# Will this change to a Trainium2 kernel pass its check?

The kernel runs 3 model parts in a row (pe, gru, lumina) on the 8 cores of one Trainium2 chip. It is written with Tile and Bass and kept as a source tree under src/, which a build step joins into one file. The check builds it, runs it in the instruction-level simulator with the race detector on, and compares the outputs with a reference. The source before the change passes.

## The change

~~~diff
--- a/src/gru/section.py
+++ b/src/gru/section.py
@@ -10,7 +10,7 @@
 BIASES = ((), (), (), (0, 1), (2, 3), (4,))
 def section(tc, a, t, k, ins, stream, tk):
     nc = tc.nc
-    s = Sems(tc, "g", own="ho yg yl yu lw fs dw fin", pe="pb pr pz pn pl pu dn fm bt yr", act="r z n da rl rp yc", dve="dv h t1 t2 zh on hb hm fy y st fi fo hr rs lf")
+    s = Sems(tc, "g", own="ho yg pl yu fs dw fin", pe="pb pr pz pn pu dn fm bt yr", act="r z n da rl rp yc", dve="dv h t1 t2 zh on hb hm fy y st fi fo hr rs lf lw yl")
     done = {}
     a.used.clear()
     with tc.tile_critical(name="gru", done=done):
@@ -71,11 +71,14 @@
         s.dn.up(mlp.spread_e(nc, a, t, stream, tk))
         s.dn.wait(nc.scalar, len(FREES) + 1)
         mlp.store_scale(nc, a, t, s)
+        s.fs.wait(nc.sync, 1)
+        for part in (1, 2):
+            tk["lw_o"] += l_load.w_o(nc, t, ins, stream, part)
         fold.second_half(nc, t, s, stream, tk, range(3, 6))
         s.bt.wait(nc.vector, 1)
         s.fs.up(fold.store(nc, a, t))
         mlp.finish_e(nc, a, t, s)
-        early = [(s.yg, ["y_g"]), (s.ho, ["hn_own"]), (s.yl, [0]), (s.yu, ["gyl", 1]), (s.lw, ["lwqkv"]), (s.fs, ["lbias", "lbv", "lwraw"]), (s.dw, ["w_down", "lw_oa"])]
+        early = [(s.yg, ["y_g"]), (s.ho, ["hn_own"]), (s.yu, ["gyl", 0, 1]), (s.fs, ["lwqkv", "lbias", "lbv", "lwraw"]), (s.dw, ["w_down"])]
         close(nc, a, s, done, "dve act pe pool", early)
 def loads(nc, t, s, ins, stream, tk):
     sp = nc.sync
--- a/src/lumina/load.py
+++ b/src/lumina/load.py
@@ -22,13 +22,14 @@
     k["lg"] += [stream.load(sp, t["lgp"][:, 64 * j : 64 * j + 64], ins[f"lumina_g_{x}n"][:].partition_broadcast(1)) for j, x in enumerate("qk")]
     k["lcs"] = [x for j, name in enumerate(("lumina_cos", "lumina_sin")) for x in rope.load(stream, sp, ins[name], t["lcs"], j, ((0, 2),))]
     return k
-def mlp_down(nc, t, ins, stream):
+def mlp_down(nc, t, ins, stream, half):
     w = ins["lumina_w_down"].rearrange("(r p m) n -> p r (m n)", r=8, m=4)
     out = t["lw_down"][:, :, :].rearrange("p (r m) n -> p r (m n)", r=8)
-    return {"lw_down": [stream.load(nc.sync, out[:, 4 * i : 4 * i + 4, :], w[:, 4 * i : 4 * i + 4, :]) for i in range(2)]}
+    four = slice(4 * half, 4 * half + 4)
+    return stream.load(nc.sync, out[:, four, :], w[:, four, :])
 def own_mod5(nc, t, every, pid):
     flat = every.rearrange("r o f -> (r o f)")[5 * c.D : 6 * c.D].unsqueeze(0)
-    nc.sync.dma_start(out=t["lm5row"][:, :], in_=flat[:, bass.ds(pid * 192, 192)])
+    nc.sync.dma_start(out=t["lm5row"][:, :], in_=flat[:, bass.ds(pid % 4 * 384, 384)])
 def gate_up(nc, t, ins, stream, i):
     name, m = ("gate", "up")[i % 2], i // 2
     w = ins["lumina_w_" + name].rearrange("(p c) n -> p c n", c=c.K)
@@ -36,8 +37,8 @@
 def w_o(nc, t, ins, stream, part):
     w = ins["lumina_w_o"].rearrange("(s d) n -> d s n", d=192)
     if part < 2:
-        return [stream.load(nc.sync, t["lw_oa"][:, i, :], w[0:128, i, :], max_dma_last_dim=SHORT) for i in range(4 * part, 4 * part + 4)]
-    return [stream.load((nc.sync, nc.gpsimd)[odd], t["lw_ob"][64 * odd : 64 * odd + 64, :, :], w[128:192, odd::2, :]) for odd in range(2)]
+        return [stream.load(nc.sync, t[f"lw_o{part}"][:, i, :], w[0:128, 4 * part + i, :], max_dma_last_dim=SHORT) for i in range(4)]
+    return [stream.load((nc.sync, nc.scalar)[odd], t["lw_ob"][64 * odd : 64 * odd + 64, :, :], w[128:192, odd::2, :]) for odd in range(2)]
 def rows(nc, t, every, stream):
     flat = every.rearrange("r o f -> (r o f)")[2 * c.D : 5 * c.D]
     return {"mod_rows": [stream.load(nc.sync, t["lmods"][:, 0:3, :], flat.rearrange("(j g f) -> g j f", j=3, g=4))]}
--- a/src/lumina/mlp.py
+++ b/src/lumina/mlp.py
@@ -3,15 +3,16 @@
 from src.lumina import config as c
 AF = mybir.ActivationFunctionType
 ALU = mybir.AluOpType
-PIECES = range(8)
+CHUNKS, STEPS = range(4), range(8)
+OUT, HALF = 384, 192
 def wires(tc):
     left = tc.alloc_semaphore("hid_left")
-    return [Wire(tc, f"hid{j}", left) for j in PIECES]
+    return [Wire(tc, f"hid{m}", left) for m in CHUNKS]
 def hidden(nc, a, t, s, stream, tk, k):
     if k == 0:
         for ticket in tk["lw_gu"]:
             stream.need(nc.tensor, ticket)
-    u, m = k // 4, k % 4
+    m, u = k // 2, k % 2
     s.sg.wait(nc.tensor, k - 1)
     s.hd.wait(nc.tensor, k - 1)
     for i, name in enumerate(("lw_gate", "lw_up")):
@@ -19,32 +20,34 @@
         for ch in range(c.K):
             last = nc.tensor.matmul(out, lhsT=t[name][:, ch, m::4], rhs=t["lh2_all"][:, :, ch, 16 * u : 16 * u + 16], start=ch == 0, stop=ch == c.K - 1)
         s.pg.up(last)
-def gate(t, k):
-    return t["lsg"][:, k % 4, 128 * (k // 4) : 128 * (k // 4) + 128]
 def silu(nc, a, t, s, k):
     s.pg.wait(nc.scalar, 2 * k + 1)
-    s.sg.up(nc.scalar.activation(gate(t, k), a.bank(2 * (k % 2), 128), AF.Silu))
+    s.sg.up(nc.scalar.activation(t["lsg"][:, k, :], a.bank(2 * (k % 2), 128), AF.Silu))
 def multiply(nc, a, t, s, k):
+    m, u = k // 2, k % 2
     s.sg.wait(nc.vector, k + 1)
     s.pg.wait(nc.vector, 2 * k + 2)
-    s.hd.up(nc.vector.tensor_tensor(out=t["lhid"][:, k, :], in0=a.bank(2 * (k % 2) + 1, 128), in1=gate(t, k), op=ALU.mult))
-def send(nc, t, s, wire, k):
-    s.hd.wait(nc.gpsimd, k + 1)
-    wire.put(nc, t["lhid_all"][:, k, :, :], t["lhid"][:, k, :], repeat="R p f -> S p R f")
-def down(nc, a, t, s, stream, tk, wire, k):
+    four = lambda x: x.unsqueeze(1).broadcast_to([128, 4, 128])
+    s.hd.up(nc.vector.tensor_tensor(out=t["lhid"][:, m, 4 * u : 4 * u + 4, :], in0=four(a.bank(2 * (k % 2) + 1, 128)), in1=four(t["lsg"][:, k, :]), op=ALU.mult))
+def send(nc, t, s, wire, m):
+    s.hd.wait(nc.gpsimd, 2 * m + 2)
+    wire.put(nc, t["lhid_all"][:, m, :, :], t["lhid"][:, m, :, :], rearrange="R p S f -> S p R f")
+def down(nc, a, t, s, stream, tk, wire, m):
     for ticket in tk["lw_down"]:
         stream.need(nc.tensor, ticket)
     wire.need(nc.tensor)
-    m = k % 4
-    for r in range(8):
-        last = nc.tensor.matmul(a.bank(4 + k // 4, 192), lhsT=t["lhid_all"][:, k, r, :], rhs=t["lw_down"][:, 4 * r + m, :], start=m + r == 0, stop=m + r == 10)
-    if m == 3:
-        s.pd.up(last)
-def finish(nc, a, t, s, u, x):
+    parts = ((0, OUT),) if m < 3 else ((0, HALF), (HALF, HALF))
+    for at, w in parts:
+        for r in range(8):
+            last = nc.tensor.matmul(a.bank(4, w, at=at), lhsT=t["lhid_all"][:, m, r, :], rhs=t["lw_down"][:, 4 * r + m, at : at + w], start=m + r == 0, stop=m + r == 10, skip_group_check=True)
+        if m == 3:
+            s.pd.up(last)
+def finish(nc, a, t, s, x):
     v = nc.vector
-    s.pd.wait(v, s.pd.count())
-    if u == 0:
-        x.need(v)
-    s.yt.wait(v, s.yt.up(v.tensor_tensor(out=t["lyt"][:, :], in0=a.bank(4 + u, 192), in1=t["lm5"][:, :], op=ALU.mult)))
-    s.y.up(v.tensor_tensor(out=t[f"ly{u}"][:, :], in0=t["lx_all"][:, u, :], in1=t["lyt"][:, :], op=ALU.add))
+    x.need(v)
+    for h in range(2):
+        cols = slice(HALF * h, HALF * h + HALF)
+        s.pd.wait(v, h + 1)
+        s.yt.wait(v, s.yt.up(v.tensor_tensor(out=t["lyt"][:, cols], in0=a.bank(4, HALF, at=HALF * h), in1=t["lm5"][:, cols], op=ALU.mult)))
+        s.y.up(v.tensor_tensor(out=t["ly"][:, cols], in0=t["lx_all"][:, cols], in1=t["lyt"][:, cols], op=ALU.add))
 
--- a/src/lumina/mod.py
+++ b/src/lumina/mod.py
@@ -54,7 +54,7 @@
     s.mr.up(nc.scalar.copy(t[f"mod{2 + i}"][:, :], a.bank(5 + i, c.W)))
 def spread_own(nc, a, t, s):
     s.m1.wait(nc.tensor, 1)
-    s.mp.up(nc.tensor.matmul(a.bank(6, 192), lhsT=t["lone"][:, :], rhs=t["lm5row"][:, :], start=True, stop=True))
+    s.mp.up(nc.tensor.matmul(a.bank(6, c.W), lhsT=t["lone"][:, :], rhs=t["lm5row"][:, :], start=True, stop=True))
     s.mp.wait(nc.scalar, s.mp.count())
-    s.mr.up(nc.scalar.copy(t["lm5"][:, :], a.bank(6, 192)))
+    s.mr.up(nc.scalar.copy(t["lm5"][:, :], a.bank(6, c.W)))
 
--- a/src/lumina/out.py
+++ b/src/lumina/out.py
@@ -1,11 +1,11 @@
 from src.common.first import to_first
-from src.lumina import config as c
-HALF, COLS = c.D // 2, c.D // 8
-def send(tc, t, u, body):
-    out = t[f"lout{u}"]
-    to_first(tc, [(lambda rank: out[:, COLS * rank : COLS * rank + COLS], t[f"ly{u}"][:, :])], [out[:, :]], f"y2_{u}", body)
-def store(nc, t, out, u, here):
+from src.lumina.mlp import OUT
+def send(tc, t, body):
+    outs = t["lout0"], t["lout1"]
+    place = lambda rank: outs[rank // 4][:, OUT * (rank % 4) : OUT * (rank % 4) + OUT]
+    to_first(tc, [(place, t["ly"][:, :])], [x[:, :] for x in outs], "y2", body)
+def store(nc, t, out, here):
     rows = out.rearrange("(n p) d -> p n d", n=2)
-    nc.sync.dma_start(out=rows[:, u, 0:HALF], in_=t[f"lout{u}"][:, 0:HALF], cond=here[0])
-    nc.scalar.dma_start(out=rows[:, u, HALF:], in_=t[f"lout{u}"][:, HALF:], cond=here[1])
+    for u, queue in enumerate((nc.sync, nc.scalar)):
+        queue.dma_start(out=rows[:, u, :], in_=t[f"lout{u}"][:, :], cond=here[u])
 
--- a/src/lumina/plan.py
+++ b/src/lumina/plan.py
@@ -26,16 +26,21 @@
     "lwqkv": ("D", 31744, (128, 6, 576), BF),
 }
 PLAN = {
-    "lw_oa": ("A", 0, (128, 8, 1536), BF),
-    "lw_ob": ("A", 24576, (128, 4, 1536), BF),
+    "lw_o0": ("A", 0, (128, 4, 1536), BF),
+    "lw_o1": ("B", 27648, (128, 4, 1536), BF),
+    "lw_ob": ("B", 39936, (128, 4, 1536), BF),
     "lw_gate": ("B", 0, (128, 12, 512), BF),
     "lw_up": ("B", 12288, (128, 12, 512), BF),
-    "lw_down": ("A", 36864, (128, 32, 192), BF),
-    "lxs": ("A", 49152, (32, 8, 192), F32),
-    "lout1": ("A", 55296, (128, 1536), BF),
+    "lw_down": ("A", 36864, (128, 32, 384), BF),
+    "lout1": ("A", 61440, (128, 1536), BF),
     "lmods": ("C", 0, (4, 4, 384), F32),
     "lgroup": ("C", 6144, (4, 128), F32),
     "lone": ("C", 6656, (1, 128), F32),
+    "lm5row": ("C", 7168, (1, 384), F32),
+    "lrb": ("C", 8704, (128, 4, 32), BF),
+    "lperm": ("C", 8960, (128, 128), F32),
+    "lxs": ("C", 9472, (128, 384), F32),
+    "lyt": ("C", 11008, (128, 384), F32),
     "mod2": ("D", 4096, (128, 384), F32),
     "mod3": ("D", 5632, (128, 384), F32),
     "mod4": ("D", 7168, (128, 384), F32),
@@ -59,21 +64,17 @@
     "lnmT": ("A", 54432, (128, 256), BF),
     "lrc": ("A", 54944, (128, 3, 256), F32),
     "lsend": ("A", 58016, (128, 8, 2, 32), BF),
-    "lrecv": ("B", 43008, (128, 8, 2, 32), BF),
-    "lrb": ("A", 60064, (128, 4, 32), BF),
-    "lmodh": ("B", 27648, (128, 384), F32),
-    "lh2": ("B", 29184, (128, 384), BF),
-    "lh2_own": ("B", 29952, (128, 12, 32), BF),
-    "lh2_all": ("B", 30720, (128, 8, 12, 32), BF),
-    "lsg": ("B", 36864, (128, 4, 256), F32),
-    "lhid": ("B", 40960, (128, 8, 128), BF),
-    "lhid_all": ("B", 44032, (128, 8, 8, 128), BF),
+    "lrecv": ("B", 52224, (128, 8, 2, 32), BF),
+    "lh2_all": ("A", 12288, (128, 8, 12, 32), BF),
+    "lsg": ("A", 18432, (128, 8, 128), F32),
+    "lhid": ("A", 22528, (128, 4, 8, 128), BF),
+    "lmodh": ("A", 30720, (128, 384), F32),
+    "lh2": ("A", 32256, (128, 384), BF),
+    "lh2_own": ("A", 33024, (128, 12, 32), BF),
+    "lhid_all": ("B", 44032, (128, 4, 8, 128), BF),
     "lout0": ("B", 60416, (128, 1536), BF),
-    "ly0": ("B", 63488, (128, 192), BF),
-    "ly1": ("B", 63872, (128, 192), BF),
-    "lyt": ("B", 64256, (128, 192), F32),
-    "lx_all": ("B", 24576, (128, 2, 192), F32),
-    "lm5": ("B", 26112, (128, 192), F32),
-    "lm5row": ("B", 26880, (1, 192), F32),
+    "ly": ("B", 63488, (128, 384), BF),
+    "lx_all": ("B", 24576, (128, 384), F32),
+    "lm5": ("B", 26112, (128, 384), F32),
 }
 
--- a/src/lumina/proj.py
+++ b/src/lumina/proj.py
@@ -12,7 +12,7 @@
         if i == 8:
             s.rb.wait(nc.tensor, 1)
         left = t["lrecv"][:, i, 0, :] if i < 8 else t["lrb"][:, i - 8, :]
-        w = t["lw_oa"][:, i, :] if i < 8 else t["lw_ob"][:, i - 8, :]
+        w = t[("lw_o0", "lw_o1", "lw_ob")[i // 4]][:, i % 4, :]
         for g in range(4):
             last = nc.tensor.matmul(a.bank(0, c.W, rows=slice(32 * g, 32 * g + 32)), lhsT=left, rhs=w[:, c.W * g : c.W * g + c.W], start=i == 0, stop=i == 11, skip_group_check=True)
     s.pj.up(last)
@@ -24,9 +24,13 @@
     s.xt.wait(v, 1)
     s.xm.up(v.tensor_tensor(out=t["lxm"][:, :], in0=t["gyl"][:, :], in1=t["lt32"][:, :], op=ALU.add))
     s.xm.wait(v, 1)
-def unfold(nc, t, s):
-    s.xm.wait(nc.scalar, 1)
-    s.rp.wait(nc.scalar, 1)
-    for g in range(4):
-        s.xs.up(nc.scalar.copy(t["lxs"][:, 2 * g : 2 * g + 2, :].rearrange("p s f -> p (s f)"), t["lxm"][32 * g : 32 * g + 32, :]))
+def permutation(nc, t, k, s):
+    cut = lambda x, pattern: x.rearrange(pattern, g=4, t=2)
+    s.pr.up(nc.vector.tensor_copy(cut(t["lperm"][:, :], "p (t g i) -> p t g i"), cut(k.ident32[:, :], "p (g t i) -> p t g i")))
+def deal(nc, a, t, s):
+    s.pr.wait(nc.tensor, 1)
+    s.xm.wait(nc.tensor, 1)
+    s.px.up(nc.tensor.matmul(a.bank(7, c.W), lhsT=t["lperm"][:, :], rhs=t["lxm"][:, :], start=True, stop=True))
+    s.px.wait(nc.scalar, 1)
+    s.xs.up(nc.scalar.copy(t["lxs"][:, :], a.bank(7, c.W)))
 
--- a/src/lumina/sections.py
+++ b/src/lumina/sections.py
@@ -9,8 +9,6 @@
     a.used.clear()
     with tc.tile_critical(name="lumina_attention", done=done):
         tk |= load.rows(nc, t, every, stream)
-        for part in (1, 2):
-            tk["lw_o"] += load.w_o(nc, t, ins, stream, part)
         rows.need(nc.tensor)
         for j in range(3):
             qkv.project(nc, a, t, s, j)
@@ -60,15 +58,16 @@
         close(nc, a, s, done, "act pe", [(s.yp, ["gyp"])])
 def project(tc, a, t, k, ins, stream, tk, heads):
     nc = tc.nc
-    s = Sems(tc, "lo", own="ho xs fin", pe="pj fm mp", act="rl rp mr", dve="rb m4 xt xm st fi fo hs hr m1")
+    s = Sems(tc, "lo", own="ho xs fin", pe="pj fm mp px", act="rl rp mr", dve="rb m4 xt xm st fi fo hs hr m1 pr")
     done = {}
     a.used.clear()
     with tc.tile_critical(name="lumina_projection", done=done):
         heads.need(nc.vector, nc.tensor)
         heads.need(nc.sync)
-        tk |= load.mlp_down(nc, t, ins, stream)
+        tk["lw_down"] = [load.mlp_down(nc, t, ins, stream, 0)]
         proj.pair_up(nc, t, s)
         s.m1.up(nc.vector.memset(t["lone"][:, :], 1.0))
+        proj.permutation(nc, t, k, s)
         proj.project(nc, a, t, s, stream, tk)
         proj.add(nc, a, t, s, stream, tk)
         ln.stats(nc, t, s, t["lxm"][:, :])
@@ -77,36 +76,26 @@
         ln.rstd(nc, t, k, s)
         ln.normalize_second(nc, t, s)
         ln.turn(nc, s, t["lh2_own"][:, :, :], t["lh2"][:, :])
-        proj.unfold(nc, t, s)
+        proj.deal(nc, a, t, s)
         mod.spread_own(nc, a, t, s)
         warm(nc, a, t, 8)
         close(nc, a, s, done, "dve pe act", [(s.ho, ["lh2_own"]), (s.xs, ["lxs"])])
-def first_tile(tc, a, t, k, stream, tk, rows, pieces, x):
+def last(tc, a, t, k, ins, stream, tk, rows, chunks, x):
     nc = tc.nc
     s = Sems(tc, "lm", own="hd y fin", pe="pg pd", act="sg", dve="yt")
     done = {}
     a.used.clear()
-    with tc.tile_critical(name="lumina_mlp_0", done=done):
-        rows.need(nc.tensor)
-        for i in range(8):
+    with tc.tile_critical(name="lumina_mlp", done=done):
+        rows.need(nc.tensor, nc.sync)
+        tk["lw_down"].append(load.mlp_down(nc, t, ins, stream, 1))
+        for i in mlp.STEPS:
             mlp.hidden(nc, a, t, s, stream, tk, i)
             mlp.silu(nc, a, t, s, i)
             mlp.multiply(nc, a, t, s, i)
-        for j in mlp.PIECES:
-            mlp.send(nc, t, s, pieces[j], j)
-        for j in range(4):
-            mlp.down(nc, a, t, s, stream, tk, pieces[j], j)
-        mlp.finish(nc, a, t, s, 0, x)
-        done[(pieces[0].left, sum(wire.n for wire in pieces))] = []
-        close(nc, a, s, done, "dve act pe", [(s.y, ["ly0"])])
-def second_tile(tc, a, t, k, stream, tk, pieces, x):
-    nc = tc.nc
-    s = Sems(tc, "ln", own="y fin", pe="pd", dve="yt")
-    done = {}
-    a.used.clear()
-    with tc.tile_critical(name="lumina_mlp_1", done=done):
-        for j in range(4, 8):
-            mlp.down(nc, a, t, s, stream, tk, pieces[j], j)
-        mlp.finish(nc, a, t, s, 1, x)
-        close(nc, a, s, done, "dve pe", [(s.y, ["ly1"])])
+        for m in mlp.CHUNKS:
+            mlp.send(nc, t, s, chunks[m], m)
+            mlp.down(nc, a, t, s, stream, tk, chunks[m], m)
+        mlp.finish(nc, a, t, s, x)
+        done[(chunks[0].left, sum(wire.n for wire in chunks))] = []
+        close(nc, a, s, done, "dve act pe", [(s.y, ["ly"])])
 
--- a/src/main.py
+++ b/src/main.py
@@ -1,9 +1,9 @@
 from src.schedule import run
 MESH = ("core_a", "core_b", "hbm")
 def input_shard_spec():
-    cols = {n: (None, MESH) for n in ("pe_w_q", "pe_w_k", "pe_w_v", "lumina_w_mod", "lumina_w_q", "lumina_w_k", "lumina_w_v", "lumina_w_gate", "lumina_w_up", "lumina_w_down")}
+    cols = {n: (None, MESH) for n in ("pe_w_q", "pe_w_k", "pe_w_v", "lumina_w_mod", "lumina_w_q", "lumina_w_k", "lumina_w_v", "lumina_w_gate", "lumina_w_up")}
     vecs = {n: (MESH,) for n in ("pe_b_q", "pe_b_k", "pe_b_v", "lumina_b_mod")}
-    return cols | vecs | {"gru_h0": (MESH, None)}
+    return cols | vecs | {"gru_h0": (MESH, None), "lumina_w_down": (None, MESH[1:])}
 def tile_stack_pe_gru_lumina_kernel(tc, ins, outs):
     run(tc, ins, outs)
 
--- a/src/schedule.py
+++ b/src/schedule.py
@@ -32,7 +32,7 @@
     tc.no_sync_barrier()
     stream = Stream(tc)
     rows, heads, rows2, x = (exchange.Wire(tc, n) for n in ("rows", "heads", "rows2", "x"))
-    pieces = mlp.wires(tc)
+    chunks = mlp.wires(tc)
     def before_mix():
         tk = front.section(tc, a, t, k, ins, stream)
         tc.no_sync_barrier()
@@ -70,14 +70,12 @@
     to_first(tc, gru_out.sends(t, y1), [y1[:, :]], "y1")
     tc.no_sync_barrier()
     sections.project(tc, a, t, k, ins, stream, tk, heads)
-    nc.sync.dma_start(out=outs[1][:, :], in_=y1[:, :], cond=pid == 0, max_dma_last_dim=2048)
     tc.no_sync_barrier()
     rows2.send(tc, (t["lh2_all"][:, :, :, :], t["lh2_own"][:, :, :]), repeat="R p q i -> S p R q i")
-    x.send(tc, *((t["lx_all"][:, u, :], t["lxs"][16 * u : 16 * u + 16, :, :]) for u in range(2)), rearrange="R j S f -> S (R j) f")
+    x.send(tc, (t["lx_all"][:, :], t["lxs"][:, :]), rearrange="R (S i) f -> S (R i) f")
     tc.no_sync_barrier()
-    l_out.send(tc, t, 0, lambda: sections.first_tile(tc, a, t, k, stream, tk, rows2, pieces, x))
+    l_out.send(tc, t, lambda: sections.last(tc, a, t, k, ins, stream, tk, rows2, chunks, x))
     tc.no_sync_barrier()
-    l_out.send(tc, t, 1, lambda: sections.second_tile(tc, a, t, k, stream, tk, pieces, x))
-    for u in range(2):
-        l_out.store(nc, t, outs[2], u, (pid == 0, pid_act == 0))
+    nc.sync.dma_start(out=outs[1][:, :], in_=y1[:, :], cond=pid == 0, max_dma_last_dim=2048)
+    l_out.store(nc, t, outs[2], (pid == 0, pid_act == 0))
 
~~~

## Review

The diff changes many entries of src/lumina/plan.py, among them lw_o1, lw_ob, lw_down, lh2_all, lsg, lhid, lxs, lperm, lyt and lm5row; lw_o1 and lperm are new, and lw_down keeps its offset and grows. Which tiles of src/lumina/plan.py, with which offsets and sizes, are placed in the arenas A, B, C and D before the change?

~~~text
$ cat -n src/lumina/plan.py | sed -n '1,80p'
1	from src.common.arena import BF, F32, I32
2	EARLY = {
3	    "w_mod": ("A", 0, (128, 12, 1152), BF),
4	    "modv": ("D", 14336, (65, 384), F32),
5	    "bmod": ("D", 64512, (65, 384), BF),
6	    "lvrow": ("D", 18688, (12, 128), BF),
7	    "condb": ("D", 18944, (128, 12), BF),
8	    "lwraw": ("C", 0, (128, 3, 12, 192), BF),
9	    "lgrow": ("C", 13824, (3, 128), BF),
10	    "lcs": ("C", 14080, (128, 2, 2, 32), BF),
11	    "lcsdup": ("C", 14336, (128, 2, 2, 128), BF),
12	    "modrow": ("D", 42112, (4, 768), F32),
13	    "cosL": ("C", 15872, (128, 256), BF),
14	    "sinL": ("D", 18944, (128, 256), BF),
15	    "scaleT": ("D", 15392, (128, 12), F32),
16	    "modb": ("D", 15680, (128, 12), BF),
17	    "lbias": ("D", 3904, (128, 16), F32),
18	    "lgv": ("D", 3968, (128, 4), F32),
19	    "lraw": ("D", 4000, (128, 12), F32),
20	    "lmv": ("D", 4064, (128, 4), F32),
21	    "lbv": ("D", 64512, (1, 192), BF),
22	    "lgp": ("D", 64256, (1, 128), BF),
23	    "lgs": ("D", 3008, (1, 4), BF),
24	    "lsb": ("D", 2944, (128, 4), F32),
25	    "lflag": ("D", 2976, (1, 1), I32),
26	    "lwqkv": ("D", 31744, (128, 6, 576), BF),
27	}
28	PLAN = {
29	    "lw_oa": ("A", 0, (128, 8, 1536), BF),
30	    "lw_ob": ("A", 24576, (128, 4, 1536), BF),
31	    "lw_gate": ("B", 0, (128, 12, 512), BF),
32	    "lw_up": ("B", 12288, (128, 12, 512), BF),
33	    "lw_down": ("A", 36864, (128, 32, 192), BF),
34	    "lxs": ("A", 49152, (32, 8, 192), F32),
35	    "lout1": ("A", 55296, (128, 1536), BF),
36	    "lmods": ("C", 0, (4, 4, 384), F32),
37	    "lgroup": ("C", 6144, (4, 128), F32),
38	    "lone": ("C", 6656, (1, 128), F32),
39	    "mod2": ("D", 4096, (128, 384), F32),
40	    "mod3": ("D", 5632, (128, 384), F32),
41	    "mod4": ("D", 7168, (128, 384), F32),
42	    "lt32": ("D", 10240, (128, 384), F32),
43	    "lxm": ("D", 11776, (128, 384), F32),
44	    "lh1": ("D", 15872, (128, 192), BF),
45	    "hn_own": ("D", 27520, (128, 6, 32), BF),
46	    "hn_all": ("D", 22528, (128, 8, 6, 32), BF),
47	    "hn2": ("A", 37248, (128, 6, 256), BF),
48	    "lqg": ("A", 40320, (128, 3, 256), BF),
49	    "lsq": ("A", 41856, (128, 3, 256), BF),
50	    "lq0": ("A", 43392, (128, 3, 256), BF),
51	    "lrs": ("A", 44928, (128, 3, 256), BF),
52	    "ltmp": ("A", 46464, (128, 3, 256), BF),
53	    "lrope": ("A", 48000, (128, 3, 256), BF),
54	    "lk2": ("A", 49536, (64, 256), BF),
55	    "lV": ("A", 50048, (128, 2, 320), BF),
56	    "lP": ("A", 51328, (128, 3, 2, 256), BF),
57	    "lln": ("A", 60416, (128, 768), F32),
58	    "lnmx": ("A", 54400, (128, 4), BF),
59	    "lnmT": ("A", 54432, (128, 256), BF),
60	    "lrc": ("A", 54944, (128, 3, 256), F32),
61	    "lsend": ("A", 58016, (128, 8, 2, 32), BF),
62	    "lrecv": ("B", 43008, (128, 8, 2, 32), BF),
63	    "lrb": ("A", 60064, (128, 4, 32), BF),
64	    "lmodh": ("B", 27648, (128, 384), F32),
65	    "lh2": ("B", 29184, (128, 384), BF),
66	    "lh2_own": ("B", 29952, (128, 12, 32), BF),
67	    "lh2_all": ("B", 30720, (128, 8, 12, 32), BF),
68	    "lsg": ("B", 36864, (128, 4, 256), F32),
69	    "lhid": ("B", 40960, (128, 8, 128), BF),
70	    "lhid_all": ("B", 44032, (128, 8, 8, 128), BF),
71	    "lout0": ("B", 60416, (128, 1536), BF),
72	    "ly0": ("B", 63488, (128, 192), BF),
73	    "ly1": ("B", 63872, (128, 192), BF),
74	    "lyt": ("B", 64256, (128, 192), F32),
75	    "lx_all": ("B", 24576, (128, 2, 192), F32),
76	    "lm5": ("B", 26112, (128, 192), F32),
77	    "lm5row": ("B", 26880, (1, 192), F32),
78	}
~~~

The result gave the old offsets. The diff puts lw_o1 and lw_ob at B 27648 to 52224, lh2_all, lsg and lhid at A 12288 to 30720. In src/lumina/sections.py the diff adds proj.deal on bank 7 ahead of mod.spread_own and warm. In which order do the sections after attention stand, and is warm imported there from a named file?

~~~text
$ cat -n src/lumina/sections.py | sed -n '1,80p'
1	from src.common.sems import Sems, close
2	from src.common.warm import warm
3	from src.gru import out as gru_out
4	from src.lumina import attention, ln, load, mlp, mod, proj, qkv
5	def attend(tc, a, t, k, ins, stream, tk, every, rows):
6	    nc = tc.nc
7	    s = Sems(tc, "la", own="sd fin", pe="pj pv ms st2 po mp", act="q0 lr rs ex ln rc mr", dve="h2 on vs sq qg tt ro gr")
8	    done = {}
9	    a.used.clear()
10	    with tc.tile_critical(name="lumina_attention", done=done):
11	        tk |= load.rows(nc, t, every, stream)
12	        for part in (1, 2):
13	            tk["lw_o"] += load.w_o(nc, t, ins, stream, part)
14	        rows.need(nc.tensor)
15	        for j in range(3):
16	            qkv.project(nc, a, t, s, j)
17	        qkv.means_and_turns(nc, a, t, k, s, (0, 1))
18	        qkv.values(nc, a, t, s, 0)
19	        qkv.means_and_turns(nc, a, t, k, s, (2,))
20	        qkv.values(nc, a, t, s, 1)
21	        for h in range(3):
22	            attention.scores(nc, a, t, s, h)
23	        for h in range(3):
24	            attention.weigh(nc, a, t, s, h)
25	        s.gr.wait(nc.tensor, 1)
26	        for i in range(3):
27	            mod.spread_rows(nc, a, t, s, stream, tk, i)
28	        for j in range(3):
29	            qkv.add_bias(nc, a, t, s, j)
30	        qkv.root(nc, a, t, k, s, (0, 1))
31	        qkv.root(nc, a, t, k, s, (2,))
32	        for i in range(2):
33	            attention.exponentials(nc, a, t, s, i)
34	        attention.invert(nc, a, t, s)
35	        for i in range(3):
36	            mod.store_rows(nc, a, t, s, i)
37	        s.gr.up(nc.vector.tensor_copy(t["lgroup"][:, :].rearrange("k (g m) -> k g m", g=4), k.ident32[0:4, 0:4].unsqueeze(2).broadcast_to([4, 4, 32])))
38	        s.on.up(nc.vector.memset(t["lV"][:, :, :], 1.0))
39	        nc.vector.memset(t["lsend"][0:64, :, 1, :], 0.0)
40	        s.on.wait(nc.vector, 1)
41	        rows.need(nc.vector)
42	        qkv.spread(nc, t, s)
43	        for j in range(3):
44	            qkv.scale_square(nc, t, s, j)
45	        qkv.turn(nc, a, t, s, (0, 1))
46	        qkv.turn(nc, a, t, s, (2,))
47	        for u in range(2):
48	            qkv.store_values(nc, a, t, s, u)
49	        attention.divide(nc, a, t, s)
50	        close(nc, a, s, done, "dve act pe", [(s.sd, ["lsend"])], [every])
51	def early_rows(tc, a, t, k, stream, tk):
52	    nc = tc.nc
53	    s = Sems(tc, "le", own="yp fin", pe="pe")
54	    done = {}
55	    a.used.clear()
56	    with tc.tile_critical(name="gru_early_rows", done=done):
57	        gru_out.early(nc, a, t, k, s, stream, tk)
58	        gru_out.store_early(nc, a, t, s)
59	        warm(nc, a, t, 6, 5)
60	        close(nc, a, s, done, "act pe", [(s.yp, ["gyp"])])
61	def project(tc, a, t, k, ins, stream, tk, heads):
62	    nc = tc.nc
63	    s = Sems(tc, "lo", own="ho xs fin", pe="pj fm mp", act="rl rp mr", dve="rb m4 xt xm st fi fo hs hr m1")
64	    done = {}
65	    a.used.clear()
66	    with tc.tile_critical(name="lumina_projection", done=done):
67	        heads.need(nc.vector, nc.tensor)
68	        heads.need(nc.sync)
69	        tk |= load.mlp_down(nc, t, ins, stream)
70	        proj.pair_up(nc, t, s)
71	        s.m1.up(nc.vector.memset(t["lone"][:, :], 1.0))
72	        proj.project(nc, a, t, s, stream, tk)
73	        proj.add(nc, a, t, s, stream, tk)
74	        ln.stats(nc, t, s, t["lxm"][:, :])
75	        ln.mix(nc, a, t, k, s, 2)
76	        ln.unmix(nc, a, t, s, 2)
77	        ln.rstd(nc, t, k, s)
78	        ln.normalize_second(nc, t, s)
79	        ln.turn(nc, s, t["lh2_own"][:, :, :], t["lh2"][:, :])
80	        proj.unfold(nc, t, s)
~~~

The section order is printed up to line 80 and warm comes from src.common.warm; its bank was not shown. In project, deal writes bank 7 ahead of spread_own and warm(nc, a, t, 8). Which bank does warm use, who else takes bank 7, and where does y1 come from, whose store the diff moves to the end?

~~~text
$ grep -rnE 'warm|def bank|a\.used|self\.used|y1\b|bank\(7|"y_g"|"gyl"|own_mod5|lm5row' src
src/pe/mlp.py:47:    out, ps = t["y_g"][:, 512 * half : 512 * half + 512], a.bank_bf(ROW_BANKS[half], 512, rows=slice(0, 96))
src/pe/front.py:3:from src.common.warm import warm
src/pe/front.py:11:        K3 x2 V2a x3 V2b k1 k2 s0 Q1a V3a s1 s2 w0 Q1b k3 s3 w1 V3b y1 q1 s4 w2 V4 w3 s5 w4 s6 w5 Q2a s7 s8 w6 Q2b
src/pe/front.py:16:         Y0 X1 x2 k0 x3 X2 q0 X3 Z0 k1 k2 k3 y1 q1 Y1 Z1 d0 y2 Y2 Z2 q2 d1 d2 d3 d4"""
src/pe/front.py:36:                warm(nc, a, t, i, 7)
src/pe/front.py:95:    a.used.clear()
src/pe/plan.py:65:    "y_g": ("D", 28672, (96, 1024), BF),
src/pe/attention.py:3:from src.common.warm import warm
src/pe/attention.py:84:    warm(nc, a, t, 7)
src/pe/attention.py:88:    warm(nc, a, t, 6)
src/pe/mlp_section.py:12:    a.used.clear()
src/pe/back.py:2:from src.common.warm import warm
src/pe/back.py:10:    a.used.clear()
src/pe/back.py:25:        warm(nc, a, t, 4, 0)
src/pe/out.py:7:    return [(lambda rank: rows[rank], t["y_g"][:, :])]
src/gru/section.py:15:    a.used.clear()
src/gru/section.py:78:        early = [(s.yg, ["y_g"]), (s.ho, ["hn_own"]), (s.yl, [0]), (s.yu, ["gyl", 1]), (s.lw, ["lwqkv"]), (s.fs, ["lbias", "lbv", "lwraw"]), (s.dw, ["w_down", "lw_oa"])]
src/gru/plan.py:27:    "gyl": ("D", 14336, (128, 384), BF),
src/gru/load.py:22:    return [stream.load(nc.sync, t["gx4"][32 * g : 32 * g + 32, :], t["y_g"][64:96, c.W * g : c.W * g + c.W]) for g in range(c.FOLD)]
src/gru/out.py:7:    return a.bank(7, HALVES[n][1], rows=slice(64 * n, 64 * n + 64))
src/gru/out.py:13:        pe.matmul(half(a, n), lhsT=k.ident[0:64, 0:64], rhs=t["y_g"][0:64, at : at + w], start=True, stop=False, skip_group_check=True)
src/gru/out.py:43:    s.yu.up(nc.scalar.copy(t["gyl"][:, :], a.bank(3, 2 * c.W)))
src/gru/out.py:60:        out.append((lambda rank, cols=cols: rows[rank, 4:6, :, cols], t["gyl"][32 * g : 32 * g + 32, :]))
src/schedule.py:49:    (y0_g, y0_e), y1 = pe_out.buffers(nc), gru_out.buffer(nc)
src/schedule.py:63:    l_load.own_mod5(nc, t, every, pid)
src/schedule.py:70:    to_first(tc, gru_out.sends(t, y1), [y1[:, :]], "y1")
src/schedule.py:73:    nc.sync.dma_start(out=outs[1][:, :], in_=y1[:, :], cond=pid == 0, max_dma_last_dim=2048)
src/common/warm.py:1:def warm(nc, a, t, n, bank=7, times=4):
src/common/arena.py:12:        self.used = used
src/common/arena.py:14:        self.used.add(name)
src/common/arena.py:23:        self.used = set()
src/common/arena.py:24:        self.t = Tensors(self.used)
src/common/arena.py:35:    def bank(self, i, cols=BANK, rows=slice(0, 128), at=0):
src/common/arena.py:38:        self.used.add(i // 2)
src/common/arena.py:40:    def bank_bf(self, i, cols=2 * BANK, rows=slice(0, 128), at=0):
src/common/arena.py:49:        names = [n for n in self.used if n not in but]
src/lumina/proj.py:25:    s.xm.up(v.tensor_tensor(out=t["lxm"][:, :], in0=t["gyl"][:, :], in1=t["lt32"][:, :], op=ALU.add))
src/lumina/sections.py:2:from src.common.warm import warm
src/lumina/sections.py:9:    a.used.clear()
src/lumina/sections.py:55:    a.used.clear()
(56 lines in all)
~~~

The grep showed warm with default bank 7 and src/gru/out.py line 7 on bank 7, and the diff puts deal on bank 7; operands and enforcement were not shown, and y1 comes from gru_out.buffer(nc). Does src/common/warm.py write bank 7 with a wait for earlier readers, and how long is the write?

~~~text
$ cat -n src/common/warm.py | sed -n '1,12p'
1	def warm(nc, a, t, n, bank=7, times=4):
2	    ones = t["ones"][:, :].unsqueeze(1).broadcast_to([128, times, 128])
3	    for _ in range(n):
4	        nc.tensor.matmul(a.bank(bank, 128 * times).rearrange("p (n c) -> p n c", n=times), lhsT=t["ones"][:, :], rhs=ones, start=True, stop=True)
~~~

The grep pointed to src/common/arena.py:12-49 for bank and used. Does bank 7 address its own PSUM bank, which columns does a call without at cover, and does the arena add any wait or only record names for the end of a section?

~~~text
$ cat -n src/common/arena.py | sed -n '1,60p'
1	from concourse import mybir
2	BF = mybir.dt.bfloat16
3	F32 = mybir.dt.float32
4	I32 = mybir.dt.int32
5	SIZE = {BF: 2, F32: 4, I32: 4}
6	REGIONS = {"A": (0, 65536), "B": (65536, 65536), "C": (131072, 16384), "D": (147456, 65344)}
7	TOTAL = 212800
8	BANK = 512
9	class Tensors(dict):
10	    def __init__(self, used):
11	        super().__init__()
12	        self.used = used
13	    def __getitem__(self, name):
14	        self.used.add(name)
15	        return super().__getitem__(name)
16	class Arena:
17	    def __init__(self, nc):
18	        self.nc = nc
19	        base = -(-nc.sbuf_base // 32) * 32
20	        self.slab = nc.alloc_sbuf_tensor("arena_slab", [128, TOTAL], mybir.dt.uint8)
21	        self.base = base
22	        self.pairs = [nc.alloc_psum_tensor(f"banks{2 * i}{2 * i + 1}", [128, 2 * BANK], F32) for i in range(4)]
23	        self.used = set()
24	        self.t = Tensors(self.used)
25	    def place(self, plan):
26	        for name, (region, offset, shape, dtype) in plan.items():
27	            start, room = REGIONS[region]
28	            size = SIZE[dtype]
29	            for n in shape[1:]:
30	                size *= n
31	            assert offset % 32 == 0 and offset + size <= room, (name, offset, size, room)
32	            assert name not in self.t, name
33	            self.t[name] = self.nc.alloc_sbuf_tensor_at(name, list(shape), dtype, offset=self.base + start + offset)
34	        return self.t
35	    def bank(self, i, cols=BANK, rows=slice(0, 128), at=0):
36	        start = BANK * (i % 2) + at
37	        assert start + cols <= 2 * BANK
38	        self.used.add(i // 2)
39	        return self.pairs[i // 2][rows, start : start + cols]
40	    def bank_bf(self, i, cols=2 * BANK, rows=slice(0, 128), at=0):
41	        return self.bank(i, cols // 2, rows, at // 2).bitcast(BF)
42	    def whole(self, *names):
43	        out = []
44	        for n in names:
45	            x = self.pairs[n] if isinstance(n, int) else dict.__getitem__(self.t, n)
46	            out.append(x[tuple(slice(None) for _ in x.shape)])
47	        return out
48	    def touched(self, *but):
49	        names = [n for n in self.used if n not in but]
50	        return self.whole(*sorted(names, key=str))
~~~

warm.py lines 1-4 write bank 7, 512 columns, with no wait; arena.py lines 35-39 check the range, record the pair and slice it, bank 7 from column 512 of pair 3. So deal's Scalar copy of bank 7 may lose to warm. Open too are lm5row over lwraw, the weights in B, y1, the changed sections and the semaphore counts. Does src/lumina/mod.py give TensorE a wait for that copy?

~~~text
$ cat -n src/lumina/mod.py | sed -n '28,62p'
28	        s.mv.up(nc.scalar.copy(t["modv"][row, :], a.bank(7, c.W, rows=row)))
29	def gather(tc, t):
30	    every = tc.nc.dram_tensor("mod_all", [8, 3, c.W], F32)
31	    exchange.gather(tc, every[:, :, :], t["modv"][0:65:32, :], "R p f -> S R p f")
32	    return every[:, :, :]
33	def load_halves(nc, t, every, stream):
34	    flat = every.rearrange("r o f -> (r o f)")[0 : 2 * c.D]
35	    return stream.load(nc.sync, t["modrow"][:, :], flat.rearrange("(r f) -> r f", r=4))
36	def columns(nc, a, t, k, s, stream, ticket):
37	    stream.need(nc.tensor, ticket)
38	    chunks = t["modrow"][:, :].rearrange("r (p q) -> r q p", q=c.K1)
39	    for q in range(c.K1):
40	        last = nc.tensor.transpose(a.bank(0, 4, at=4 * q), chunks[:, q, :], k.ident32[0:4, 0:4])
41	    s.mt.up(last)
42	def store_columns(nc, a, t, s):
43	    s.mt.wait(nc.vector, 1)
44	    ps = a.bank(0, 4 * c.K1).rearrange("p (q n h) -> p n h q", q=c.K1, n=2)
45	    cut = lambda x: x.rearrange("p (h q) -> p h q", h=2)
46	    nc.vector.tensor_copy(cut(t["modb"][:, :]), ps[:, 0])
47	    s.mc.up(nc.vector.tensor_scalar(cut(t["scaleT"][:, :]), ps[:, 1], 1.0, None, ALU.add))
48	def spread_rows(nc, a, t, s, stream, tk, i):
49	    for ticket in tk["mod_rows"]:
50	        stream.need(nc.tensor, ticket)
51	    s.mp.up(nc.tensor.matmul(a.bank(5 + i, c.W), lhsT=t["lgroup"][:, :], rhs=t["lmods"][:, i, :], start=True, stop=True))
52	def store_rows(nc, a, t, s, i):
53	    s.mp.wait(nc.scalar, i + 1)
54	    s.mr.up(nc.scalar.copy(t[f"mod{2 + i}"][:, :], a.bank(5 + i, c.W)))
55	def spread_own(nc, a, t, s):
56	    s.m1.wait(nc.tensor, 1)
57	    s.mp.up(nc.tensor.matmul(a.bank(6, 192), lhsT=t["lone"][:, :], rhs=t["lm5row"][:, :], start=True, stop=True))
58	    s.mp.wait(nc.scalar, s.mp.count())
59	    s.mr.up(nc.scalar.copy(t["lm5"][:, :], a.bank(6, 192)))
~~~

mod.py lines 55-59 give TensorE a wait on s.m1 alone, so that function has no wait for deal's Scalar copy. The changed section.py also moves yl, lw and pl between shared and own semaphores. Who increments and waits on these?

~~~text
$ grep -rnE 's\.(yl|pl|lw|yu|fs|dw|px|pr|xs|xm|m1|rb)\.|def (close|up|wait|need|count)|class |alloc_semaphore|wait_ge|then_inc' src
src/pe/mlp.py:8:def up(nc, a, t, s, stream, tk, m):
src/pe/mlp.py:36:    s.xm.wait(nc.vector, 2)
src/pe/ln_m.py:95:        s.xm.up(v.tensor_tensor(out=t["xT"][:, cut, :], in0=a.bank(6 + half, 384).rearrange("p (c r) -> p c r", c=4), in1=shift, op=ALU.add))
src/pe/qkv.py:18:def count(turns, engine, ops, m):
src/gru/recur.py:22:    s.pr.wait(nc.scalar, step + 1)
src/gru/section.py:59:        s.yl.wait(nc.vector, 1)
src/gru/section.py:70:        s.dw.up(down_e(nc, a, t, s, e, mlp.M))
src/gru/section.py:76:        s.fs.up(fold.store(nc, a, t))
src/gru/out.py:31:    s.pl.up(last)
src/gru/out.py:33:    s.yl.wait(nc.tensor, 1)
src/gru/out.py:43:    s.yu.up(nc.scalar.copy(t["gyl"][:, :], a.bank(3, 2 * c.W)))
src/gru/out.py:50:    s.pl.wait(nc.vector, 1)
src/gru/out.py:52:    s.yl.up(nc.vector.tensor_tensor(out=t["gy4"][:, :], in0=a.bank(0, c.W), in1=t["gx4"][:, :], op=ALU.add))
src/common/arena.py:9:class Tensors(dict):
src/common/arena.py:16:class Arena:
src/common/stream.py:2:class Stream:
src/common/stream.py:12:            self.rings[key] = [0, [self.tc.alloc_semaphore(f"load_{name}_{i}") for i in range(depth)]]
src/common/stream.py:16:            queue.wait_ge(sem, 16 * turn)
src/common/stream.py:17:        queue.dma_start(out=out, in_=in_, **how).then_inc(sem, 16)
src/common/stream.py:20:    def need(self, engine, ticket):
src/common/stream.py:24:            engine.wait_ge(sem, value)
src/common/consts.py:14:class Consts:
src/common/turns.py:5:class Turns:
src/common/exchange.py:16:class Wire:
src/common/exchange.py:19:        self.came, self.left = tc.alloc_semaphore(f"{name}_came"), left or tc.alloc_semaphore(f"{name}_left")
src/common/exchange.py:29:    def need(self, *engines):
src/common/exchange.py:31:            engine.wait_ge(self.came, self.n)
src/common/sems.py:2:class Sem:
src/common/sems.py:4:        self.sem = tc.alloc_semaphore(name)
src/common/sems.py:10:    def count(self):
src/common/sems.py:12:    def up(self, inst, by=1):
src/common/sems.py:13:        inst.then_inc(self.sem, by)
src/common/sems.py:16:    def wait(self, engine, value):
src/common/sems.py:20:            engine.wait_ge(self.sem, value)
src/common/sems.py:22:class Sems:
src/common/sems.py:37:def close(nc, a, s, done, engines, early=(), dram=(), most=None, late=()):
src/build.py:43:class Module:
src/build.py:112:            self.edit(n.lineno, line.index(n.name.encode(), line.index(b"class " if isinstance(n, ast.ClassDef) else b"def ", n.col_offset) + 4), n.name, self.prefix + n.name)
src/build.py:175:    def needs(a, b, seen):  # whether loading a needs b loaded first
src/lumina/proj.py:7:    s.rb.up(last)
(49 lines in all)
~~~

The grep printed 40 of 49 lines: yl is raised by VectorE at src/gru/out.py:52, while s.pl.up stands at line 31 of that file and s.fs.up at src/gru/section.py:76; lw and the px lines were not shown, nor the bodies of Sems and close. In src/gru/section.py, which loads and waits stand around the new s.fs.wait(nc.sync, 1)?

~~~text
$ cat -n src/gru/section.py | sed -n '11,90p'
11	def section(tc, a, t, k, ins, stream, tk):
12	    nc = tc.nc
13	    s = Sems(tc, "g", own="ho yg yl yu lw fs dw fin", pe="pb pr pz pn pl pu dn fm bt yr", act="r z n da rl rp yc", dve="dv h t1 t2 zh on hb hm fy y st fi fo hr rs lf")
14	    done = {}
15	    a.used.clear()
16	    with tc.tile_critical(name="gru", done=done):
17	        e = iter(range(mlp.M))
18	        for b in range(6):
19	            drive.all_rows(nc, a, t, s, stream, tk, b)
20	        for step in range(c.STEPS):
21	            for gate in (0, 2, 1):
22	                if step == 0:
23	                    drive.share(nc, a, t, s, stream, tk, 0, gate)
24	                recur.state_share(nc, a, t, s, stream, tk, step, gate)
25	            if step + 1 < c.STEPS:
26	                drive.share(nc, a, t, s, stream, tk, step + 1, 0)
27	                down_e(nc, a, t, s, e, 1)
28	                for gate in (2, 1):
29	                    drive.share(nc, a, t, s, stream, tk, step + 1, gate)
30	            if step == 0:
31	                mlp.turn_back(nc, a, t, k, s)
32	            else:
33	                down_e(nc, a, t, s, e, 2)
34	            bias = fold.biases(nc, a, t, stream, tk, BIASES[step])
35	        s.bt.up(bias)
36	        out.last(nc, a, t, s, stream, tk)
37	        nc.scalar.preload_act_table_set("sigmoid_and_others")
38	        for b in (1, 3, 5):
39	            drive.store_all(nc, a, t, s, b)
40	        for step in range(c.STEPS):
41	            recur.gates(nc, a, t, s, step)
42	            if step == 0:
43	                mlp.store_rows(nc, a, t, s, 0)
44	            fold.first_half(nc, t, s, stream, tk, FIRST_HALVES[step])
45	        nc.scalar.preload_act_table_set("natural_log_exp_and_others")
46	        drive.first_state(nc, t, s, stream, tk)
47	        for b in (0, 2, 4):
48	            drive.store_all(nc, a, t, s, b)
49	        for step in range(c.STEPS):
50	            recur.products(nc, a, t, s, step)
51	            recur.next_state(nc, t, s, step)
52	            if step == 0:
53	                mlp.store_rows(nc, a, t, s, 1)
54	                loads(nc, t, s, ins, stream, tk)
55	            if step == 4:
56	                out.residual(nc, t, s, stream, tk)
57	            fold.second_half(nc, t, s, stream, tk, SECOND_HALVES[step])
58	        out.add_last(nc, a, t, s)
59	        s.yl.wait(nc.vector, 1)
60	        ln.stats(nc, t, s, t["gy4"][:, :])
61	        down_e(nc, a, t, s, e, 3)
62	        ln.mix(nc, a, t, k, s, 2)
63	        down_e(nc, a, t, s, e, 6)
64	        ln.unmix(nc, a, t, s, 2)
65	        ln.rstd(nc, t, k, s)
66	        ln.normalize(nc, t, s, t["lh1"][:, :], t["gy4"][:, :])
67	        ln.turn(nc, s, t["hn_own"][:, :, :], t["lh1"][:, :])
68	        out.unfold(nc, a, t, s)
69	        out.store_unfolded(nc, a, t, s)
70	        s.dw.up(down_e(nc, a, t, s, e, mlp.M))
71	        s.dn.up(mlp.spread_e(nc, a, t, stream, tk))
72	        s.dn.wait(nc.scalar, len(FREES) + 1)
73	        mlp.store_scale(nc, a, t, s)
74	        fold.second_half(nc, t, s, stream, tk, range(3, 6))
75	        s.bt.wait(nc.vector, 1)
76	        s.fs.up(fold.store(nc, a, t))
77	        mlp.finish_e(nc, a, t, s)
78	        early = [(s.yg, ["y_g"]), (s.ho, ["hn_own"]), (s.yl, [0]), (s.yu, ["gyl", 1]), (s.lw, ["lwqkv"]), (s.fs, ["lbias", "lbv", "lwraw"]), (s.dw, ["w_down", "lw_oa"])]
79	        close(nc, a, s, done, "dve act pe pool", early)
80	def loads(nc, t, s, ins, stream, tk):
81	    sp = nc.sync
82	    tk["lw_o"] = []
83	    s.hm.wait(sp, 4)
84	    tk["lw_gu"] = [l_load.gate_up(nc, t, ins, stream, 0)]
85	    s.yg.wait(sp, 2)
86	    tk["gx4"] = load.last_rows(nc, t, stream)
87	    s.hm.wait(sp, 6)
88	    tk["lw_gu"] += [l_load.gate_up(nc, t, ins, stream, i) for i in (1, 2)]
89	    s.dn.wait(sp, 1)
90	    tk["lw_o"] += l_load.w_o(nc, t, ins, stream, 0)
~~~

In the changed section.py SP waits for s.fs and then loads parts 1 and 2, while lw_ob's odd half goes on Scalar's queue, which has s.dn but no s.fs wait. Whether SP can block fold.store was not shown past line 90. Which tiles of src/gru lie in arenas A, B and C, from which offset?

~~~text
$ grep -rnE '": \("(A|B|C)", [0-9]+' src/gru
src/gru/plan.py:3:    "w_in": ("B", 0, (128, 6, 2304), BF),
src/gru/plan.py:4:    "w_back": ("B", 27648, (128, 6, 2304), BF),
src/gru/plan.py:5:    "gw_o": ("B", 55296, (128, 6, 768), BF),
~~~

The grep over src/gru printed three tiles in B: w_in, gw_o and w_back, which lies at 27648 to 55296, under lw_o1, lw_ob and lrecv; the tiles of src/pe in A, B and C were not shown. In src/schedule.py, what stands before own_mod5, the sends and the y1 store?

~~~text
$ cat -n src/schedule.py | sed -n '22,82p'
22	    a = Arena(nc)
23	    k = Consts(tc, a)
24	    t = a.place(PE_PLAN)
25	    a.place(LUMINA_EARLY)
26	    a.place(GRU_PLAN)
27	    a.place(LUMINA_PLAN)
28	    nc.vector.memset(t["ones"][:, :], 1.0)
29	    nc.vector.memset(t["V"][:, :, 64:128], 1.0)
30	    k.early(nc)
31	    k.sums(nc)
32	    tc.no_sync_barrier()
33	    stream = Stream(tc)
34	    rows, heads, rows2, x = (exchange.Wire(tc, n) for n in ("rows", "heads", "rows2", "x"))
35	    pieces = mlp.wires(tc)
36	    def before_mix():
37	        tk = front.section(tc, a, t, k, ins, stream)
38	        tc.no_sync_barrier()
39	        load.own_rows(nc, t, ins)
40	        pid = nc.sync.partition_id()
41	        tc.no_sync_barrier()
42	        attention_true_max.again(tc, a, t, k)
43	        return tk, (pid, nc.scalar.partition_id(), nc.gpsimd.partition_id())
44	    tk, (pid, pid_act, pid_pool) = exchange.scatter(tc, [(t["recv"][:, :, :], t["send"][:, :, :])], body=before_mix)
45	    back.section(tc, a, t, k, ins, stream, tk)
46	    every = mod.gather(tc, t)
47	    mlp_section.section(tc, a, t, k, ins, stream, tk, every)
48	    tc.no_sync_barrier()
49	    (y0_g, y0_e), y1 = pe_out.buffers(nc), gru_out.buffer(nc)
50	    flag = l_true_max.load_flag(nc, t)
51	    tc.no_sync_barrier()
52	    gru_section.section(tc, a, t, k, ins, stream, tk)
53	    tc.no_sync_barrier()
54	    to_first(tc, pe_out.send_g(t, y0_g), [y0_g[:, :]], "y0_g")
55	    pe_out.store(nc.gpsimd, y0_g, outs[0], pid_pool == 0)
56	    tc.no_sync_barrier()
57	    rows.send(tc, (t["hn_all"][:, :, :, :], t["hn_own"][:, :, :]), repeat="R p q i -> S p R q i")
58	    tc.no_sync_barrier()
59	    to_first(tc, pe_out.send_e(t, y0_e), [y0_e[:, :]], "y0_e")
60	    tc.no_sync_barrier()
61	    sections.attend(tc, a, t, k, ins, stream, tk, every, rows)
62	    pe_out.store(nc.sync, y0_e, outs[0], pid == 0)
63	    l_load.own_mod5(nc, t, every, pid)
64	    l_true_max.again(tc, a, t, k, flag)
65	    tc.no_sync_barrier()
66	    heads.send(tc, (t["lrecv"][:, :, :, :], t["lsend"][:, :, :, :]), rearrange="R p S n i -> S p R n i")
67	    tc.no_sync_barrier()
68	    sections.early_rows(tc, a, t, k, stream, tk)
69	    tc.no_sync_barrier()
70	    to_first(tc, gru_out.sends(t, y1), [y1[:, :]], "y1")
71	    tc.no_sync_barrier()
72	    sections.project(tc, a, t, k, ins, stream, tk, heads)
73	    nc.sync.dma_start(out=outs[1][:, :], in_=y1[:, :], cond=pid == 0, max_dma_last_dim=2048)
74	    tc.no_sync_barrier()
75	    rows2.send(tc, (t["lh2_all"][:, :, :, :], t["lh2_own"][:, :, :]), repeat="R p q i -> S p R q i")
76	    x.send(tc, *((t["lx_all"][:, u, :], t["lxs"][16 * u : 16 * u + 16, :, :]) for u in range(2)), rearrange="R j S f -> S (R j) f")
77	    tc.no_sync_barrier()
78	    l_out.send(tc, t, 0, lambda: sections.first_tile(tc, a, t, k, stream, tk, rows2, pieces, x))
79	    tc.no_sync_barrier()
80	    l_out.send(tc, t, 1, lambda: sections.second_tile(tc, a, t, k, stream, tk, pieces, x))
81	    for u in range(2):
82	        l_out.store(nc, t, outs[2], u, (pid == 0, pid_act == 0))
~~~

schedule.py puts own_mod5 at line 63 after gru at line 52, and the y1 store at line 73 before the change; the kind of y1's buffer was not shown. The bank 7 hazard decides most if the detector covers PSUM across engines. What do the library lines say about race detection?

~~~text
$ grep -rnE '(race|Race|RACE).*(psum|PSUM|detect|happens|write)|(psum|PSUM).*(race|Race)|detect_race|race_detect' lib/concourse
(library or docs, not printed)
~~~

The grep over lib/concourse showed in bass.py line 1412 that race detection defaults to on and a stub in race_detector.pyi; PSUM coverage was not shown. The changed src/gru/section.py makes yl and lw shared. How does src/common/sems.py count shared semaphores, and do its lines add any wait for a PSUM reader?

~~~text
$ cat -n src/common/sems.py | sed -n '1,65p'
1	ENGINES = {"pe": "tensor", "act": "scalar", "dve": "vector", "pool": "gpsimd"}
2	class Sem:
3	    def __init__(self, tc, name):
4	        self.sem = tc.alloc_semaphore(name)
5	        self.n = self.base = 0
6	        self.seen = {}
7	    def rebase(self):
8	        self.base = self.n
9	        return self
10	    def count(self):
11	        return self.n - self.base
12	    def up(self, inst, by=1):
13	        inst.then_inc(self.sem, by)
14	        self.n += by
15	        return self.count()
16	    def wait(self, engine, value):
17	        key = str(engine.engine)
18	        value += self.base
19	        if value > self.base and value > self.seen.get(key, 0):
20	            engine.wait_ge(self.sem, value)
21	            self.seen[key] = value
22	class Sems:
23	    banks = {}
24	    @classmethod
25	    def start(cls):
26	        cls.banks.clear()
27	    def __init__(self, tc, section, own="", **by_engine):
28	        for name in own.split():
29	            setattr(self, name, Sem(tc, f"{section}_{name}"))
30	        for engine, names in by_engine.items():
31	            bank = self.banks.setdefault(engine, [])
32	            for i, name in enumerate(names.split()):
33	                if i == len(bank):
34	                    bank.append(Sem(tc, f"{engine}_{i}"))
35	                assert not hasattr(self, name), name
36	                setattr(self, name, bank[i].rebase())
37	def close(nc, a, s, done, engines, early=(), dram=(), most=None, late=()):
38	    named = [n for _, names in early for n in names]
39	    for sem, names in early:
40	        done[(sem.sem, sem.n)] = a.whole(*names)
41	    if most:
42	        done[(most.sem, most.n)] = a.touched(*named, *late)
43	    for e in engines.split():
44	        s.fin.up(getattr(nc, ENGINES[e]).drain(fusable=True))
45	    done[(s.fin.sem, s.fin.n)] = (a.whole(*late) if most else a.touched(*named)) + list(dram)
~~~

In sems.py each name under own has a semaphore of its own, names under an engine take that engine's shared ones by position and count from a rebased value, and lines 16-21 add no wait beyond the one written. No printed line orders deal's Scalar read of bank 7 before warm. What does the check return for the changed kernel?

## Verdict

1. The change replaces unfold by deal: TensorE writes bank 7, Scalar waits for s.px and copies it to lxs. spread_own and warm(nc, a, t, 8) follow.
2. Before, unfold copied lxm with Scalar and spread_own used bank 6, so warm's bank 7 had no reader among those lines.
3. Now warm.py:1-4 defaults to bank 7 and writes 512 columns with start=True, over the 384 that deal's copy reads. After deal, the printed lines write one wait for TensorE, s.m1 in spread_own (mod.py:56), raised by a memset ahead of project. s.px orders matmul before copy; nothing printed orders copy before warm. arena.py:35-39 and sems.py:16-21 add no wait beyond those written. This likely fires.
4. lw_o1, lw_ob (B 27648-52224) fall on w_back (27648-55296). SP waits for s.fs; Scalar's half follows s.dn, raised at spread_e behind TensorE's recurrence. That likely suffices; w_back's readers were not opened.
5. lm5row (C 7168) lies on lwraw (C 0-13824); own_mod5 is at schedule.py:63, after gru at line 52, and fs releases lwraw: likely ordered.
6. yl and lw become shared; sems.py counts each from its base. lw's raise was not printed: open.
7. Also open: y1's buffer, pe tiles in A and C, whether SP blocks fold.store, the pid % 4 mapping, and the detector's PSUM coverage. Step 3 weighs most: data race.

Forecast: data race.

## The check

~~~text
tile_stack_pe_gru_lumina.py: 49 modules, 2275 lines
E   concourse.bass_interp.WorkerRaceCondition: Worker process crashed during simulation: 2 (exit code 1), 3 (exit code 1), 4 (exit code 1), 5 (exit code 1), 6 (exit code 1), 7 (exit code 1), 8 (exit code 1)
E   Worker 2 raised bass_rust.PsumBankConflict: PSUM bank conflict (core 1): PE WRITE(banks67) and the earlier Activation READ(banks67) both use PSUM bank 7, partitions 0-31, and nothing orders them: the earlier instruction is Activation instruction #172 and engine PE is only synchronized with Activation instructions through #169. Two engines may not access one 2048-byte PSUM bank within the same 32-partition quadrant at the same time, reads included and whether or not their bytes overlap (here partitions 0-127 on Activation and 0-127 on PE): the bank is one single-ported RAM per partition and the hardware does not arbitrate. On trn2 the NEFF runs to completion and NRT reports TRAINIUM_NC_ERROR_TYPE_PSUM_COLLISION (NRT_EXEC_COMPLETED_WITH_ERR, code 1004), a colliding read can return corrupted data and a colliding Activation or DVE write is mostly dropped; measured for every pairing of a PE write, an Activation read or write and a DVE read or write in one block, clean across quadrants and across banks. Order the two with a semaphore wait, or put them on different banks. (neuron-cc's s
E   Prior Instruction I-5177 : ACT TensorCopy wait:S[le_fin]>=2 out=[dt.float32@timed_kernel/lxs_232_set:[[384, 128], [1, 384]]] in=[dt.float32@banks67_set+512:[[1024, 128], [1, 384]]]  update:S[lo_xs]++1 layer=timed_kernel
E   Current Instruction I-5182 :  PE Matmult out=[dt.float32@banks67_set+512:[[1024, 128], [1, 512]]] in=[dt.bfloat16@timed_kernel/ones_160_set:[[128, 128], [0, 4], [1, 128]], dt.bfloat16@timed_kernel/ones_160_set:[[128, 128], [1, 128]]] start_tensor_calc=True stop_tensor_calc=True tile_size=(128, 128) tile_position=(0, 0)  layer=timed_kernel
E   Prior READ AP: PhysicalAccessPattern(ap=[[1024, 128], [1, 384]], offset=512, dtype=dt.float32, dynamic_ap_info=None, memref='banks67', memsetref='banks67_set', shape_register=None, bass_ap=None)
E   Current WRITE AP: PhysicalAccessPattern(ap=[[1024, 128], [1, 512]], offset=512, dtype=dt.float32, dynamic_ap_info=None, memref='banks67', memsetref='banks67_set', shape_register=None, bass_ap=None)
E   Prior Instruction Traceback:
E     File "test_sim_stack_pe_gru_lumina.py", line 1161, in test_tile_stack_pe_gru_lumina
E       _rtest()
E     File "test_sim_stack_pe_gru_lumina.py", line 867, in test_tile_stack_pe_gru_lumina
E       _ret = tile_stack_pe_gru_lumina_kernel(tc, ins, outs)
E     File "src/main.py:8, in tile_stack_pe_gru_lumina_kernel
E       schedule__run(tc, ins, outs)
E     File "src/schedule.py:72, in schedule__run
E       lumina_sections__project(tc, a, t, k, ins, stream, tk, heads)
E     File "src/lumina/sections.py:79, in lumina_sections__project
E       lumina_proj__deal(nc, a, t, s)
E     File "src/lumina/proj.py:35, in lumina_proj__deal
E       s.xs.up(nc.scalar.copy(t["lxs"][:, :], a.bank(7, lumina_config__W)))
E   Current Instruction Traceback:
E     File "test_sim_stack_pe_gru_lumina.py", line 1161, in test_tile_stack_pe_gru_lumina
E       _rtest()
E     File "test_sim_stack_pe_gru_lumina.py", line 867, in test_tile_stack_pe_gru_lumina
E       _ret = tile_stack_pe_gru_lumina_kernel(tc, ins, outs)
E     File "src/main.py:8, in tile_stack_pe_gru_lumina_kernel
E       schedule__run(tc, ins, outs)
E     File "src/schedule.py:72, in schedule__run
E       lumina_sections__project(tc, a, t, k, ins, stream, tk, heads)
E     File "src/lumina/sections.py:81, in lumina_sections__project
E       common_warm__warm(nc, a, t, 8)
E     File "src/common/warm.py:4, in common_warm__warm
E       nc.tensor.matmul(a.bank(bank, 128 * times).rearrange("p (n c) -> p n c", n=times), lhsT=t["ones"][:, :], rhs=ones, start=True, stop=True)
E   (The other workers' errors are in this exception's `raised`, and on stderr.)
1 failed
~~~

## Finding the cause

The output named PE's warm write and Scalar's lxs copy on bank 7 as unordered, as step 3 of the verdict gave. A different bank for deal in src/lumina/proj.py lines 30-35 can be one that the section leaves free. Which banks do the lines of src/lumina take, ln.mix and unmix included?

~~~text
$ grep -rnE 'bank(_bf)?\(|warm\(' src/lumina
src/lumina/proj.py:17:            last = nc.tensor.matmul(a.bank(0, c.W, rows=slice(32 * g, 32 * g + 32)), lhsT=left, rhs=w[:, c.W * g : c.W * g + c.W], start=i == 0, stop=i == 11, skip_group_check=True)
src/lumina/proj.py:23:    s.xt.up(v.tensor_tensor(out=t["lt32"][:, :], in0=a.bank(0, c.W), in1=t["mod2"][:, :], op=ALU.mult))
src/lumina/proj.py:33:    s.px.up(nc.tensor.matmul(a.bank(7, c.W), lhsT=t["lperm"][:, :], rhs=t["lxm"][:, :], start=True, stop=True))
src/lumina/proj.py:35:    s.xs.up(nc.scalar.copy(t["lxs"][:, :], a.bank(7, c.W)))
src/lumina/sections.py:57:        warm(nc, a, t, 6, 5)
src/lumina/sections.py:81:        warm(nc, a, t, 8)
src/lumina/tables.py:13:            last = rope.transpose(nc, t["lcsdup"], j, n, 2, n, k.ident, a.bank(2, 256, at=256 * j))
src/lumina/tables.py:19:        last = nc.vector.tensor_copy(dst, a.bank(2, 256, at=256 * j).rearrange("p (m s i) -> p s m i", m=2, s=8))
src/lumina/mlp.py:19:        out = a.bank(2 * (k % 2) + i, 128).rearrange("p (s i) -> p s i", s=8)
src/lumina/mlp.py:25:    s.sg.up(nc.scalar.activation(t["lsg"][:, k, :], a.bank(2 * (k % 2), 128), AF.Silu))
src/lumina/mlp.py:31:    s.hd.up(nc.vector.tensor_tensor(out=t["lhid"][:, m, 4 * u : 4 * u + 4, :], in0=four(a.bank(2 * (k % 2) + 1, 128)), in1=four(t["lsg"][:, k, :]), op=ALU.mult))
src/lumina/mlp.py:42:            last = nc.tensor.matmul(a.bank(4, w, at=at), lhsT=t["lhid_all"][:, m, r, :], rhs=t["lw_down"][:, 4 * r + m, at : at + w], start=m + r == 0, stop=m + r == 10, skip_group_check=True)
src/lumina/mlp.py:51:        s.yt.wait(v, s.yt.up(v.tensor_tensor(out=t["lyt"][:, cols], in0=a.bank(4, HALF, at=HALF * h), in1=t["lm5"][:, cols], op=ALU.mult)))
src/lumina/bound.py:18:    s.lp.up(nc.tensor.matmul(a.bank(0, 1, at=120), lhsT=t["ones"][0:1, :], rhs=t["lgs"][:, 2:3], start=True, stop=True))
src/lumina/bound.py:22:    s.lb.wait(v, s.lb.up(v.tensor_copy(sb[:, 2:3], a.bank(0, 1, at=120))))
src/lumina/attention_true_max.py:15:        ps = a.bank(0, 256)
src/lumina/attention_true_max.py:19:        row = a.bank_bf(1, 128, rows=slice(0, 1))
src/lumina/attention_true_max.py:23:        ps = a.bank(2, 256)
src/lumina/attention_true_max.py:30:        nc.tensor.matmul(a.bank(bank, 256, at=at), lhsT=t["lV"][:, u, v : v + 128], rhs=t["lP"][:, h, u, :], start=u == 0, stop=u == 1)
src/lumina/attention_true_max.py:32:    nc.vector.reciprocal(rc, a.bank(bank, 256, rows=sums, at=at))
src/lumina/attention_true_max.py:34:    attend.weigh(nc, t["lsend"][out, :, slot, :], cut(a.bank(bank, 256, rows=out, at=at)), cut(rc))
src/lumina/mod.py:9:    s.qt.up(nc.tensor.transpose(a.bank_bf(6, 12), t["lvrow"][:, :], k.ident[0:12, 0:12]))
src/lumina/mod.py:12:    s.qs.up(nc.scalar.activation(t["condb"][:, :], a.bank_bf(6, 12), AF.Silu))
src/lumina/mod.py:17:            last = nc.tensor.matmul(a.bank(7, c.W, rows=slice(32 * n, 32 * n + 1)), lhsT=t["condb"][:, ch : ch + 1], rhs=t["w_mod"][:, ch, c.W * n : c.W * n + c.W], start=ch == 0, stop=False)
src/lumina/mod.py:22:        last = nc.tensor.matmul(a.bank(7, c.W, rows=row), lhsT=t["ones"][row, 0:1], rhs=t["bmod"][row, :], start=False, stop=True)
src/lumina/mod.py:28:        s.mv.up(nc.scalar.copy(t["modv"][row, :], a.bank(7, c.W, rows=row)))
src/lumina/mod.py:40:        last = nc.tensor.transpose(a.bank(0, 4, at=4 * q), chunks[:, q, :], k.ident32[0:4, 0:4])
src/lumina/mod.py:44:    ps = a.bank(0, 4 * c.K1).rearrange("p (q n h) -> p n h q", q=c.K1, n=2)
src/lumina/mod.py:51:    s.mp.up(nc.tensor.matmul(a.bank(5 + i, c.W), lhsT=t["lgroup"][:, :], rhs=t["lmods"][:, i, :], start=True, stop=True))
src/lumina/mod.py:54:    s.mr.up(nc.scalar.copy(t[f"mod{2 + i}"][:, :], a.bank(5 + i, c.W)))
src/lumina/mod.py:57:    s.mp.up(nc.tensor.matmul(a.bank(6, c.W), lhsT=t["lone"][:, :], rhs=t["lm5row"][:, :], start=True, stop=True))
src/lumina/mod.py:59:    s.mr.up(nc.scalar.copy(t["lm5"][:, :], a.bank(6, c.W)))
src/lumina/fold.py:9:    s.gt.up(nc.tensor.transpose(a.bank_bf(0, 4, at=160)[:, 0:3], t["lgrow"][:, :], k.ident[0:3, 0:3]))
src/lumina/fold.py:18:            last = nc.tensor.matmul(a.bank(4, 1, rows=slice(p, p + m), at=100 + col), lhsT=weight(t, ch, at, m), rhs=t["modb"][:, ch : ch + 1], start=ch == 0, stop=ch == c.K - 1, skip_group_check=True)
src/lumina/fold.py:20:        last = nc.tensor.matmul(a.bank(4, 192, rows=slice(0, 1), at=256), lhsT=t["modb"][:, ch : ch + 1], rhs=weight(t, ch, 384, 192), start=ch == 0, stop=ch == c.K - 1, skip_group_check=True)
src/lumina/fold.py:24:    nc.vector.tensor_copy(t["lgv"][:, 0:3], a.bank_bf(0, 4, at=160)[:, 0:3])
src/lumina/fold.py:26:    nc.vector.tensor_copy(t["lbias"][:, 0:3], a.bank(4, 3, at=100))
src/lumina/fold.py:27:    return nc.vector.tensor_copy(t["lbv"][:, :], a.bank(4, 192, rows=slice(0, 1), at=256))
src/lumina/ln.py:15:    s.fm.up(norm.fold_mix(nc, a.bank(bank, 2), k.mix4, t["lmv"][:, 0:2]))
src/lumina/ln.py:18:    s.fo.up(nc.vector.tensor_copy(t["lmv"][:, 0:2], a.bank(bank, 2)))
(53 lines in all)
~~~

Banks 0, 6 and 7 occur in proj.py, mod.py and warm's default, and sections.py calls ln.mix with bank 2; bank 3 lies in the pair of bank 2, and no project line printed takes it. Which crashed workers does check.log name, and whose conflict does it print?

~~~text
$ grep -rnE 'Worker [0-9]+ raised|PsumBankConflict|RaceCondition:|SemaphoreRace' check.log
394:E   concourse.bass_interp.WorkerRaceCondition: Worker process crashed during simulation: 2 (exit code 1), 3 (exit code 1), 4 (exit code 1), 5 (exit code 1), 6 (exit code 1), 7 (exit code 1), 8 (exit code 1)
395:E   Worker 2 raised bass_rust.PsumBankConflict: PSUM bank conflict (core 1): PE WRITE(banks67) and the earlier Activation READ(banks67) both use PSUM bank 7, partitions 0-31, and nothing orders them: the earlier instruction is Activation instruction #172 and engine PE is only synchronized with Activation instructio
~~~

The grep over src/lumina gave the bank numbers but only a parameter for ln.py's lines 15 and 18. Does the project section of the changed src/lumina/sections.py pass bank 2 to ln.mix and ln.unmix, and does its close drain Scalar, VectorE and TensorE so that bank 3 is released in order?

~~~text
$ cat -n src/lumina/sections.py | sed -n '59,102p'
59	def project(tc, a, t, k, ins, stream, tk, heads):
60	    nc = tc.nc
61	    s = Sems(tc, "lo", own="ho xs fin", pe="pj fm mp px", act="rl rp mr", dve="rb m4 xt xm st fi fo hs hr m1 pr")
62	    done = {}
63	    a.used.clear()
64	    with tc.tile_critical(name="lumina_projection", done=done):
65	        heads.need(nc.vector, nc.tensor)
66	        heads.need(nc.sync)
67	        tk["lw_down"] = [load.mlp_down(nc, t, ins, stream, 0)]
68	        proj.pair_up(nc, t, s)
69	        s.m1.up(nc.vector.memset(t["lone"][:, :], 1.0))
70	        proj.permutation(nc, t, k, s)
71	        proj.project(nc, a, t, s, stream, tk)
72	        proj.add(nc, a, t, s, stream, tk)
73	        ln.stats(nc, t, s, t["lxm"][:, :])
74	        ln.mix(nc, a, t, k, s, 2)
75	        ln.unmix(nc, a, t, s, 2)
76	        ln.rstd(nc, t, k, s)
77	        ln.normalize_second(nc, t, s)
78	        ln.turn(nc, s, t["lh2_own"][:, :, :], t["lh2"][:, :])
79	        proj.deal(nc, a, t, s)
80	        mod.spread_own(nc, a, t, s)
81	        warm(nc, a, t, 8)
82	        close(nc, a, s, done, "dve pe act", [(s.ho, ["lh2_own"]), (s.xs, ["lxs"])])
83	def last(tc, a, t, k, ins, stream, tk, rows, chunks, x):
84	    nc = tc.nc
85	    s = Sems(tc, "lm", own="hd y fin", pe="pg pd", act="sg", dve="yt")
86	    done = {}
87	    a.used.clear()
88	    with tc.tile_critical(name="lumina_mlp", done=done):
89	        rows.need(nc.tensor, nc.sync)
90	        tk["lw_down"].append(load.mlp_down(nc, t, ins, stream, 1))
91	        for i in mlp.STEPS:
92	            mlp.hidden(nc, a, t, s, stream, tk, i)
93	            mlp.silu(nc, a, t, s, i)
94	            mlp.multiply(nc, a, t, s, i)
95	        for m in mlp.CHUNKS:
96	            mlp.send(nc, t, s, chunks[m], m)
97	            mlp.down(nc, a, t, s, stream, tk, chunks[m], m)
98	        mlp.finish(nc, a, t, s, x)
99	        done[(chunks[0].left, sum(wire.n for wire in chunks))] = []
100	        close(nc, a, s, done, "dve act pe", [(s.y, ["ly"])])
~~~

check.log lines 394 and 395 name seven crashed workers and print the conflict of one of them, on bank 7, and sections.py lines 64-82 pass bank 2 to ln.mix and ln.unmix and close drains dve, pe and act. Pair 1 therefore already belongs to this section. Does the check pass once deal's matmul and copy use bank 3?

The message names PsumBankConflict on bank 7: TensorE's write from src/common/warm.py line 4 against Scalar's earlier read from src/lumina/proj.py line 35. The change adds deal, whose matmul at line 33 fills bank 7 and whose copy to lxs waits for s.px. TensorE then runs spread_own, which waits for s.m1 (mod.py line 56) and not for the copy, and warm(nc, a, t, 8) at src/lumina/sections.py line 81, which takes its default bank 7. The message says that TensorE is synchronized with Scalar through instruction 169, while the copy is 172. The choice of bank 7 in deal set it off. The printed bank lines for the section give banks 0, 2, 6 and 7, so bank 3, in the pair of bank 2, is free there.

~~~diff
--- a/src/lumina/proj.py
+++ b/src/lumina/proj.py
@@ -30,7 +30,7 @@
 def deal(nc, a, t, s):
     s.pr.wait(nc.tensor, 1)
     s.xm.wait(nc.tensor, 1)
-    s.px.up(nc.tensor.matmul(a.bank(7, c.W), lhsT=t["lperm"][:, :], rhs=t["lxm"][:, :], start=True, stop=True))
+    s.px.up(nc.tensor.matmul(a.bank(3, c.W), lhsT=t["lperm"][:, :], rhs=t["lxm"][:, :], start=True, stop=True))
     s.px.wait(nc.scalar, 1)
-    s.xs.up(nc.scalar.copy(t["lxs"][:, :], a.bank(7, c.W)))
+    s.xs.up(nc.scalar.copy(t["lxs"][:, :], a.bank(3, c.W)))
 
~~~

The bank 7 conflict should disappear, since warm and deal then use different banks. The later MLP section uses bank 3 after the close of the projection, which drains TensorE and Scalar, so the check likely passes. A second fault hidden behind the first conflict remains possible.

~~~text
tile_stack_pe_gru_lumina.py: 49 modules, 2275 lines
E   concourse.bass_interp.WorkerRaceCondition: Worker process crashed during simulation: 1 (exit code 1), 2 (exit code 1), 3 (exit code 1), 5 (exit code 1), 6 (exit code 1), 7 (exit code 1), 8 (exit code 1)
E   Worker 1 raised bass_rust.PsumBankConflict: PSUM bank conflict (core 0): DVE READ(banks45) and the earlier PE WRITE(banks45) both use PSUM bank 4, partitions 0-31, and nothing orders them: the earlier instruction is PE instruction #2253 and engine DVE is only synchronized with PE instructions through #2249. Two engines may not access one 2048-byte PSUM bank within the same 32-partition quadrant at the same time, reads included and whether or not their bytes overlap (here partitions 0-127 on PE and 0-127 on DVE): the bank is one single-ported RAM per partition and the hardware does not arbitrate. On trn2 the NEFF runs to completion and NRT reports TRAINIUM_NC_ERROR_TYPE_PSUM_COLLISION (NRT_EXEC_COMPLETED_WITH_ERR, code 1004), a colliding read can return corrupted data and a colliding Activation or DVE write is mostly dropped; measured for every pairing of a PE write, an Activation read or write and a DVE read or write in one block, clean across quadrants and across banks. Order the two with a semaphore wait, or put them on different banks. (neuron-cc's scheduler fences such pairs,
E   Prior Instruction I-5511 :  PE Matmult out=[dt.float32@banks45_set+192:[[1024, 128], [1, 192]]] in=[dt.bfloat16@timed_kernel/lw_down_224_set+5952:[[12288, 128], [1, 192]], dt.bfloat16@timed_kernel/lhid_all_264_set+3456:[[4096, 128], [1, 128]]] start_tensor_calc=False stop_tensor_calc=False tile_size=(128, 128) tile_position=(0, 0)  layer=timed_kernel
E   Current Instruction I-5518 : DVE TensorTensor wait:S[PE_88]>=410 out=[dt.float32@timed_kernel/lyt_233_set:[[384, 128], [1, 192]]] in=[dt.float32@banks45_set:[[1024, 128], [1, 192]], dt.float32@timed_kernel/lm5_268_set:[[384, 128], [1, 192]]] op=AluOpType.mult  update:S[dve_0]++1 layer=timed_kernel
E   Prior WRITE AP: PhysicalAccessPattern(ap=[[1024, 128], [1, 192]], offset=192, dtype=dt.float32, dynamic_ap_info=None, memref='banks45', memsetref='banks45_set', shape_register=None, bass_ap=None)
E   Current READ AP: PhysicalAccessPattern(ap=[[1024, 128], [1, 192]], offset=0, dtype=dt.float32, dynamic_ap_info=None, memref='banks45', memsetref='banks45_set', shape_register=None, bass_ap=None)
E   Prior Instruction Traceback:
E     File "test_sim_stack_pe_gru_lumina.py", line 1161, in test_tile_stack_pe_gru_lumina
E       _rtest()
E     File "test_sim_stack_pe_gru_lumina.py", line 867, in test_tile_stack_pe_gru_lumina
E       _ret = tile_stack_pe_gru_lumina_kernel(tc, ins, outs)
E     File "src/main.py:8, in tile_stack_pe_gru_lumina_kernel
E       schedule__run(tc, ins, outs)
E     File "src/schedule.py:77, in schedule__run
E       lumina_out__send(tc, t, lambda: lumina_sections__last(tc, a, t, k, ins, stream, tk, rows2, chunks, x))
E     File "src/lumina/out.py:6, in lumina_out__send
E       common_first__to_first(tc, [(place, t["ly"][:, :])], [x[:, :] for x in outs], "y2", body)
E     File "src/common/first.py:13, in common_first__to_first
E       body()
E     File "src/schedule.py:77, in <lambda>
E       lumina_out__send(tc, t, lambda: lumina_sections__last(tc, a, t, k, ins, stream, tk, rows2, chunks, x))
E     File "src/lumina/sections.py:97, in lumina_sections__last
E       lumina_mlp__down(nc, a, t, s, stream, tk, chunks[m], m)
E     File "src/lumina/mlp.py:42, in lumina_mlp__down
E       last = nc.tensor.matmul(a.bank(4, w, at=at), lhsT=t["lhid_all"][:, m, r, :], rhs=t["lw_down"][:, 4 * r + m, at : at + w], start=m + r == 0, stop=m + r == 10, skip_group_check=True)
E   Current Instruction Traceback:
E     File "test_sim_stack_pe_gru_lumina.py", line 1161, in test_tile_stack_pe_gru_lumina
E       _rtest()
E     File "test_sim_stack_pe_gru_lumina.py", line 867, in test_tile_stack_pe_gru_lumina
E       _ret = tile_stack_pe_gru_lumina_kernel(tc, ins, outs)
E     File "src/main.py:8, in tile_stack_pe_gru_lumina_kernel
E       schedule__run(tc, ins, outs)
E     File "src/schedule.py:77, in schedule__run
E       lumina_out__send(tc, t, lambda: lumina_sections__last(tc, a, t, k, ins, stream, tk, rows2, chunks, x))
E     File "src/lumina/out.py:6, in lumina_out__send
E       common_first__to_first(tc, [(place, t["ly"][:, :])], [x[:, :] for x in outs], "y2", body)
E     File "src/common/first.py:13, in common_first__to_first
E       body()
E     File "src/schedule.py:77, in <lambda>
E       lumina_out__send(tc, t, lambda: lumina_sections__last(tc, a, t, k, ins, stream, tk, rows2, chunks, x))
...
E       lumina_mlp__finish(nc, a, t, s, x)
E     File "src/lumina/mlp.py:51, in lumina_mlp__finish
E       s.yt.wait(v, s.yt.up(v.tensor_tensor(out=t["lyt"][:, cols], in0=a.bank(4, lumina_mlp__HALF, at=lumina_mlp__HALF * h), in1=t["lm5"][:, cols], op=lumina_mlp__ALU.mult)))
E   (The other workers' errors are in this exception's `raised`, and on stderr.)
1 failed
~~~

Bank 7 is cleared; the message now names bank 4, written by TensorE at mlp.py line 42 for the second half while VectorE reads the first half at line 51. Bank 5 lies in the same pair. What do lines 35 to 52 of src/lumina/mlp.py hold exactly, so that the halves can go to two banks?

~~~text
$ cat -n src/lumina/mlp.py | sed -n '33,54p'
33	    s.hd.wait(nc.gpsimd, 2 * m + 2)
34	    wire.put(nc, t["lhid_all"][:, m, :, :], t["lhid"][:, m, :, :], rearrange="R p S f -> S p R f")
35	def down(nc, a, t, s, stream, tk, wire, m):
36	    for ticket in tk["lw_down"]:
37	        stream.need(nc.tensor, ticket)
38	    wire.need(nc.tensor)
39	    parts = ((0, OUT),) if m < 3 else ((0, HALF), (HALF, HALF))
40	    for at, w in parts:
41	        for r in range(8):
42	            last = nc.tensor.matmul(a.bank(4, w, at=at), lhsT=t["lhid_all"][:, m, r, :], rhs=t["lw_down"][:, 4 * r + m, at : at + w], start=m + r == 0, stop=m + r == 10, skip_group_check=True)
43	        if m == 3:
44	            s.pd.up(last)
45	def finish(nc, a, t, s, x):
46	    v = nc.vector
47	    x.need(v)
48	    for h in range(2):
49	        cols = slice(HALF * h, HALF * h + HALF)
50	        s.pd.wait(v, h + 1)
51	        s.yt.wait(v, s.yt.up(v.tensor_tensor(out=t["lyt"][:, cols], in0=a.bank(4, HALF, at=HALF * h), in1=t["lm5"][:, cols], op=ALU.mult)))
52	        s.y.up(v.tensor_tensor(out=t["ly"][:, cols], in0=t["lx_all"][:, cols], in1=t["lyt"][:, cols], op=ALU.add))
~~~

Lines 39-51 of mlp.py put both halves of the output in bank 4 and let VectorE read the first half after the first s.pd raise, while TensorE still writes the second. Does the check pass once the halves accumulate in banks 4 and 5, with the half-by-half finish kept?

The message names PsumBankConflict on bank 4: VectorE's read of columns 0-191 at src/lumina/mlp.py line 51 against TensorE's earlier write of columns 192-383 at line 42. For m equal to 3, line 39 splits the output into two parts of 192 columns. Line 44 raises s.pd after the first part, and line 50 lets VectorE start on it at count 1, while TensorE runs the eight matmuls of the second part in the same bank. Their bytes differ, but the message bars two engines from being in the same 32-partition quadrant of a bank together. The change set it off by putting both column halves in a.bank(4) and letting VectorE start on the first at s.pd 1; the old code used bank 4 + k // 4, one bank for each value of k // 4. Giving each half its own bank, for every m, keeps the early finish.

~~~diff
--- a/src/lumina/mlp.py
+++ b/src/lumina/mlp.py
@@ -36,10 +36,9 @@
     for ticket in tk["lw_down"]:
         stream.need(nc.tensor, ticket)
     wire.need(nc.tensor)
-    parts = ((0, OUT),) if m < 3 else ((0, HALF), (HALF, HALF))
-    for at, w in parts:
+    for bank, at in ((4, 0), (5, HALF)):
         for r in range(8):
-            last = nc.tensor.matmul(a.bank(4, w, at=at), lhsT=t["lhid_all"][:, m, r, :], rhs=t["lw_down"][:, 4 * r + m, at : at + w], start=m + r == 0, stop=m + r == 10, skip_group_check=True)
+            last = nc.tensor.matmul(a.bank(bank, HALF), lhsT=t["lhid_all"][:, m, r, :], rhs=t["lw_down"][:, 4 * r + m, at : at + HALF], start=m + r == 0, stop=m + r == 10, skip_group_check=True)
         if m == 3:
             s.pd.up(last)
 def finish(nc, a, t, s, x):
@@ -48,6 +47,6 @@
     for h in range(2):
         cols = slice(HALF * h, HALF * h + HALF)
         s.pd.wait(v, h + 1)
-        s.yt.wait(v, s.yt.up(v.tensor_tensor(out=t["lyt"][:, cols], in0=a.bank(4, HALF, at=HALF * h), in1=t["lm5"][:, cols], op=ALU.mult)))
+        s.yt.wait(v, s.yt.up(v.tensor_tensor(out=t["lyt"][:, cols], in0=a.bank(4 + h, HALF), in1=t["lm5"][:, cols], op=ALU.mult)))
         s.y.up(v.tensor_tensor(out=t["ly"][:, cols], in0=t["lx_all"][:, cols], in1=t["lyt"][:, cols], op=ALU.add))
 
~~~

The bank 4 conflict should disappear: VectorE reads bank 4 after s.pd reaches 1, while TensorE then writes bank 5, which VectorE reads at count 2. The sums keep their terms, so the values should stay as intended. The check likely passes, as the conflict arose near the kernel's end.

~~~text
tile_stack_pe_gru_lumina.py: 49 modules, 2274 lines
Relative error of output 0 in the simulator: 3.136e-03
Relative error of output 1 in the simulator: 4.228e-03
Relative error of output 2 in the simulator: 4.836e-03
1 passed
~~~

The fix was run again with one part left out at a time (lines of the changed kernel):
- src/lumina/mlp.py:39: needed; without it: E   NameError: name 'bank' is not defined
- src/lumina/mlp.py:42: needed; without it: E   NameError: name 'w' is not defined
- src/lumina/mlp.py:51: needed; without it: E   AssertionError: relative error 1.335002e-01 > 2e-2 in output 2
- src/lumina/proj.py:33: needed; without it: E   AssertionError: relative error 9.910195e-01 > 2e-2 in output 2
- src/lumina/proj.py:35: needed; without it: E   concourse.bass_interp.WorkerRaceCondition: Worker process crashed during simulation: 1 (exit code 1), 2 (exit code 1), 4 (exit code 1), 5 (exit code 1), 6 (exit code 1), 7 (exit code 1), 8 (exit c

## Why

In src/lumina/proj.py, deal had TensorE write PSUM bank 7 and Scalar copy it to lxs; warm, called at src/lumina/sections.py line 81, wrote bank 7 with no wait for that copy. The first run named this pair as a PsumBankConflict. With deal on bank 3, the second run named bank 4 in src/lumina/mlp.py: s.pd at 1 let VectorE read columns 0-191 with nothing ordering that read against TensorE's writes of columns 192-383. With the halves in banks 4 and 5, the check passed.

The first try's forecast weighed only deal's bank; lines 42 and 51 of mlp.py, already printed, put both halves in bank 4.

In these runs, a TensorE write and another engine's read on the same partitions of one PSUM bank, with nothing ordering them, failed, even on disjoint columns, and separate banks held.

Read before the verdict: src/lumina/plan.py:1-80, src/lumina/sections.py:1-80, src/common/warm.py:1-12, src/common/arena.py:1-60, src/lumina/mod.py:28-62, src/gru/section.py:11-90, src/schedule.py:22-82, src/common/sems.py:1-65.
